# Will this change to a Trainium2 kernel pass its check?

The kernel runs 3 model parts in a row (bertl, olmo1, exaone) on the 8 cores of one Trainium2 chip. It is written with Tile and Bass and kept as a source tree under src/, which a build step joins into one file. The check builds it, runs it in the instruction-level simulator with the race detector on, and compares the outputs with a reference. The source before the change passes.

## The change

~~~diff
--- a/src/bertl/ffn.py
+++ b/src/bertl/ffn.py
@@ -1,26 +1,31 @@
 from src.bertl.config import A, B, CHUNKS
 from src.common.base import ACT, P
 from src.common.order import end
-def up(k, name):
+def up(k, name, chunk):
     nc, t, g = k.nc, k.t, A if name == "A" else B
     made, done = k.pe[0], k.ac[0]
     hid, n, blocks = t[f"b_hid{name}"], 8 * g.tok, g.width // P
-    tiles = [[(q * blocks + b, f"b_xg{chunk}", (b % 2) * P + q * g.tok) for b in range(2 * i, 2 * i + 2) for q in range(g.parts)] for i, chunk in enumerate(CHUNKS[name])]
-    order = [(j, x) for x in tiles[0] for j in range(4)] if len(tiles) > 1 else []
-    order += [(j, x) for j in range(4) for x in tiles[-1]]
-    left = [8] * 4
-    with k.section(f"b_up{name}") as ends:
-        for i, (j, (kt, xg, at)) in enumerate(order):
-            ins = nc.tensor.matmul(k.bank[j][:, 0:n], t["b_wup"][:, kt, j::4], t[xg][:, :, at : at + g.tok], start=left[j] == 8, stop=left[j] == 1)
-            left[j] -= 1
-            if name == "A" and not i:
-                k.pe[1].up(ins)
-            if not left[j]:
+    xg, last = t[f"b_xg{name}{chunk}"], chunk == len(CHUNKS[name]) - 1
+    tiles = [(q * blocks + 2 * chunk + b, b * P + q * g.tok) for b in range(2) for q in range(g.parts)]
+    def step(j, i):
+        kt, at = tiles[i]
+        return nc.tensor.matmul(k.bank[j][:, 0:n], t["b_wup"][:, kt, j::4], xg[:, :, at : at + g.tok], start=not chunk and not i, stop=last and i == len(tiles) - 1)
+    with k.section(f"b_up{name}{chunk}") as ends:
+        if last:
+            for j in range(4):
+                for i in range(len(tiles)):
+                    ins = step(j, i)
                 made.up(ins)
                 nc.scalar.wait_ge(made.sem, j + 1)
                 done.up(nc.scalar.activation(hid[:, j, :], k.bank[j][:, 0:n], ACT.Gelu_apprx_tanh, bias=t["b_bup"][:, j : j + 1], scale=1.0))
-        end(ends, made, *(t[f"b_xg{chunk}"] for chunk in CHUNKS[name]), t["b_wup"])
-        end(ends, done, hid, t["b_bup"], *k.bank[0:4])
+            end(ends, done, hid, t["b_bup"], *k.bank[0:4])
+        else:
+            made.up(step(0, 0))
+            for i, j in [(i, j) for i in range(len(tiles)) for j in range(4)][1:]:
+                ins = step(j, i)
+            made.up(ins)
+            end(ends, made, *k.bank[0:4])
+        end(ends, made, xg, t["b_wup"])
 def down(k, name):
     nc, t, g = k.nc, k.t, A if name == "A" else B
     made, by_ve, by_ac = k.pe[1], k.ve[0], k.ac[1]
--- a/src/bertl/out.py
+++ b/src/bertl/out.py
@@ -2,25 +2,28 @@
 from src.common import rows, vectors
 from src.common.order import end
 BANKS = {"A": (0, 1, 2, 7), "B": (6, 4, 5)}
-def project(k):
+def residual(k):
     nc, t, made = k.nc, k.t, k.pe[0]
-    with k.section("b_project") as ends:
+    with k.section("b_residual") as ends:
         for name, g in GROUPS:
             bank, own = k.bank[BANKS[name][0]], slice(0, 64) if name == "A" else slice(64, 96)
             for q in range(g.parts):
                 nc.tensor.matmul(bank[q * g.tok : (q + 1) * g.tok, 0 : g.width], t["ident"][own, own], t["b_xo"][own, q * g.width : (q + 1) * g.width], start=True, stop=False, skip_group_check=True)
-            vectors.add(k, bank, t[f"b_vec{name}"][:, VECTORS.index("b_o"), :], g.parts, g.width)
+            made.up(vectors.add(k, bank, t[f"b_vec{name}"][:, VECTORS.index("b_o"), :], g.parts, g.width))
+            end(ends, made, bank, t[f"b_vec{name}"], t[f"sel{g.parts}"])
+        end(ends, made, t["b_xo"], t["ident"])
+def project(k):
+    nc, t, made = k.nc, k.t, k.pe[0]
+    with k.section("b_project") as ends:
         for name, g in GROUPS:
             col = 0 if name == "A" else 64
             bank = k.bank[BANKS[name][0]]
             for r in range(8):
                 for q in range(g.parts):
                     ins = nc.tensor.matmul(bank[q * g.tok : (q + 1) * g.tok, 0 : g.width], t["b_got"][:, r, col : col + g.tok], t[f"b_wo{r // 2}"][:, r % 2, q * g.width : (q + 1) * g.width], start=False, stop=r == 7, skip_group_check=True)
-                if not r and name == "A":
-                    k.pe[1].up(ins)
             made.up(ins)
-            end(ends, made, bank, t[f"b_vec{name}"], t[f"sel{g.parts}"])
-        end(ends, made, t["b_got"], t["b_xo"], t["ident"], *(t[f"b_wo{i}"] for i in range(4)))
+            end(ends, made, bank)
+        end(ends, made, t["b_got"], *(t[f"b_wo{i}"] for i in range(4)))
 def spread(k, names):
     jobs = [(k.t[f"b_{v}{n}"], k.t[f"b_vec{n}"], k.t[f"b_vec{n}"][:, VECTORS.index(v), :], g.parts) for v in names for n, g in GROUPS]
     vectors.spread(k, "b_spread" + names[0], jobs, (4, 5))
--- a/src/olmo1/close.py
+++ b/src/olmo1/close.py
@@ -2,20 +2,20 @@
 from src.common.order import after, end
 def target(k, name, half):
     return k.t[f"o_allB{half}"][:, 0, :] if name == "B" else k.t["o_y1A"][:]
-def run(k, name, half):
+def run(k, name, halves):
     nc, t = k.nc, k.t
     pe, ve = k.pe[3], k.ve[3]
-    bank, src = k.bank[7 if name == "A" else 4], t[f"o_yg{half}"][:].rearrange("p r (b c) -> p r b c", c=32)
-    part = slice(64 * half, 64 * half + 64)
-    with k.section(f"o_close{name}{half}") as ends:
+    bank = k.bank[7 if name == "A" else 4]
+    src = [t[f"o_yg{h}"][:].rearrange("p r (b c) -> p r b c", c=32) for h in range(2)]
+    part = slice(64 * halves[0], 64 * halves[-1] + 64)
+    with k.section(f"o_close{name}{halves[0]}") as ends:
         for b in range(4):
             for r in range(8):
-                for q in range(2):
-                    to = bank[64 * half + q * 32 : 64 * half + q * 32 + 32, b * P : (b + 1) * P]
-                    ins = nc.tensor.matmul(to, src[:, r, 4 * q + b, :], t["ident"][:], start=r == 0, stop=r == 7)
+                for q in range(2 * halves[0], 2 * halves[-1] + 2):
+                    ins = nc.tensor.matmul(bank[q * 32 : q * 32 + 32, b * P : (b + 1) * P], src[q // 2][:, r, (4 * q + b) % 8, :], t["ident"][:], start=r == 0, stop=r == 7)
         pe.up(ins)
         after(nc.vector, pe)
-        ve.up(nc.vector.tensor_tensor(target(k, name, half)[part, :], bank[part, :], t[f"o_x1{name}"][part, :], ALU.add))
-        end(ends, pe, t[f"o_yg{half}"], t["ident"])
-        end(ends, ve, t[f"o_allB{half}" if name == "B" else "o_y1A"], bank, t[f"o_x1{name}"])
+        ve.up(nc.vector.tensor_tensor(target(k, name, halves[0])[part, :], bank[part, :], t[f"o_x1{name}"][part, :], ALU.add))
+        end(ends, pe, *(t[f"o_yg{h}"] for h in halves), t["ident"])
+        end(ends, ve, t[f"o_allB{halves[0]}" if name == "B" else "o_y1A"], bank, t[f"o_x1{name}"])
 
--- a/src/olmo1/ffn.py
+++ b/src/olmo1/ffn.py
@@ -10,15 +10,18 @@
         for i in range(8):
             ins = step(k, name, n, j, bank, chunk, i)
     return ins
+def gates_begin(k, name):
+    made = k.pe[1]
+    with k.section(f"o_gates{name}0") as ends:
+        made.up(step(k, name, "g", 0, k.bank[0], 0, 0))
+        for i, j in [(i, j) for i in range(8) for j in range(4)][1:]:
+            ins = step(k, name, "g", j, k.bank[j], 0, i)
+        made.up(ins)
+        end(ends, made, *(k.t[f"o_wg{i}"] for i in range(0, 8, 2)), k.t[f"o_hg{name}0"], *k.bank[0:4])
 def gates(k, name):
     nc, t = k.nc, k.t
     made, acted = k.pe[0], k.ac[0]
-    with k.section(f"o_gates{name}") as ends:
-        for i in range(8):
-            for j in range(4):
-                ins = step(k, name, "g", j, k.bank[j], 0, i)
-                if not i and not j:
-                    k.pe[1].up(ins)
+    with k.section(f"o_gates{name}1") as ends:
         for j in range(8):
             if j >= 4:
                 nc.tensor.wait_ge(acted.sem, j - 3)
--- a/src/olmo1/fold.py
+++ b/src/olmo1/fold.py
@@ -2,7 +2,7 @@
 from src.common.order import end
 def run(k, n):
     nc, t = k.nc, k.t
-    raw, col = t[f"o_raw{n}"], 256 * "qkv".index(n)
+    raw, out = t[f"o_raw{n}"], t[f"o_wf{n}"]
     half, whole = k.ac[2], k.ve[2]
     with k.section(f"o_fold{n}") as ends:
         for u in range(8):
@@ -11,6 +11,6 @@
                 nc.scalar.wait_ge(whole.sem, u - 3)
             half.up(nc.scalar.activation(tmp, raw[:, u, :], ACT.Copy, scale=t["cols"][:, u : u + 1]))
             nc.vector.wait_ge(half.sem, u + 1)
-            whole.up(nc.vector.scalar_tensor_tensor(t["o_wf"][:, u, col : col + 256], raw[:, 8 + u, :], t["cols"][:, 8 + u : 9 + u], tmp, ALU.mult, ALU.add))
-        end(ends, whole, raw, t["o_wf"], t["o_fold"], t["cols"])
+            whole.up(nc.vector.scalar_tensor_tensor(out[:, u, :], raw[:, 8 + u, :], t["cols"][:, 8 + u : 9 + u], tmp, ALU.mult, ALU.add))
+        end(ends, whole, raw, out, t["o_fold"], t["cols"])
 
--- a/src/olmo1/plan.py
+++ b/src/olmo1/plan.py
@@ -3,7 +3,7 @@
 def table():
     raw = (("q", 119, "b_up", "b_close"), ("k", 139, "b_up", "b_close"), ("v", 131, "b_close", "o_enter"))
     rows = [(f"o_raw{n}", at * KB, (P, 16, 256), BF, first, last) for n, at, first, last in raw]
-    rows += [("o_wf", 163 * KB, (P, 8, 768), BF, "b_out", "o_qkv"), ("o_fold", 127 * KB, (P, 4, 256), F32, "b_out", "o_enter")]
+    rows += [*((f"o_wf{n}", (163 + 4 * i) * KB, (P, 8, 256), BF, "b_out", "o_qkv") for i, n in enumerate("qkv")), ("o_fold", 127 * KB, (P, 4, 256), F32, "b_out", "o_enter")]
     rows += [(f"o_cs{i}", (179 + i) * KB, (P, 4, P), BF, "start", "b_flip") for i in range(2)]
     rows += [("vecs", 181 * KB, (48, P), BF, "start", "b_flip"), ("cols", 205 * KB + 512, (P, 48), F32, "b_flip", "end")]
     rows += [("o_cst", 193 * KB, (P, 2, 512), BF, "b_flip", "o_qkv")]
--- a/src/olmo1/qkv.py
+++ b/src/olmo1/qkv.py
@@ -7,7 +7,7 @@
     made, swapped, valued, _ = k.pe
     raw, out_v = k.ac[0], k.ac[1]
     first, turned = k.ve[0], k.ve[1]
-    wf, cst = t["o_wf"], t["o_cst"]
+    cst = t["o_cst"]
     rope = t["o_rope"]
     qbank, sbank, vbank = [k.bank[i] for i in (0, 1, 4, 5)], [k.bank[i] for i in (6, 7)], [k.bank[i] for i in (2, 3)]
     with k.section("o_qkv") as ends:
@@ -15,16 +15,15 @@
             return [(4 * q + 2 * chunk + b, b * 128 + q * 64) for b in range(2) for q in range(2)]
         def project(u, chunk):
             h, n = TURNED[u]
-            col = (0 if n == "q" else 256) + 128 * h
             for i, (kt, at) in enumerate(tiles(chunk)):
-                ins = nc.tensor.matmul(qbank[u][:], wf[:, kt, col : col + 128], t[f"o_ng{chunk}"][:, :, at : at + 64], start=not chunk and not i, stop=bool(chunk) and i == 3)
+                ins = nc.tensor.matmul(qbank[u][:], t[f"o_wf{n}"][:, kt, 128 * h : 128 * h + 128], t[f"o_ng{chunk}"][:, :, at : at + 64], start=not chunk and not i, stop=bool(chunk) and i == 3)
             return ins
         def values(i, chunk):
             for r in range(4):
                 part = slice(r % 2 * 64, r % 2 * 64 + 64)
                 for j, (kt, at) in enumerate(tiles(chunk)):
                     first = not chunk and not j and r < 2
-                    ins = nc.tensor.matmul(vbank[i][part, r // 2 * 256 : r // 2 * 256 + 256], t[f"o_ng{chunk}"][:, 4 * i + r, at : at + 64], wf[:, kt, 512:768], start=first, stop=bool(chunk) and j == 3, skip_group_check=True)
+                    ins = nc.tensor.matmul(vbank[i][part, r // 2 * 256 : r // 2 * 256 + 256], t[f"o_ng{chunk}"][:, 4 * i + r, at : at + 64], t["o_wfv"][:, kt, :], start=first, stop=bool(chunk) and j == 3, skip_group_check=True)
             return ins
         def swap(u):
             nc.tensor.wait_ge(raw.sem, u + 1)
@@ -67,7 +66,7 @@
             k.ve[2].up(second)
             nc.vector.wait_ge(k.ve[2].sem, u + 1)
             turned.up(nc.vector.tensor_tensor(t[f"o_{n}{h}"][:], rope[:, 2, :], rope[:, 3, :], ALU.add))
-        end(ends, swapped, t["o_ng0"], t["o_ng1"], wf, t["swap"])
+        end(ends, swapped, t["o_ng0"], t["o_ng1"], *(t[f"o_wf{n}"] for n in "qkv"), t["swap"])
         end(ends, raw, *qbank)
         end(ends, out_v, t["o_v"], *vbank)
         end(ends, turned, rope, cst, *sbank, *(t[f"o_{n}{h}"] for h, n in TURNED))
--- a/src/schedule.py
+++ b/src/schedule.py
@@ -30,11 +30,11 @@
     bridge(k, 7, 14)
     b_flip.run(k)
     b_attend.run(k)
-    o_tables.run(k)
-    bridge(k, 7, 10)
     with meeting(k, [t["b_got"]]) as m:
         scatter(m, 0, t["b_got"][:], t["b_mix"][:])
     b_out.spread(k, ("g_a", "b_a"))
+    b_out.residual(k)
+    bridge(k, 7, 8)
     b_out.project(k)
     with meeting(k, [t[f"b_xg{c}"] for c in ("A0", "A1", "B0")]) as m:
         for i, (n, g) in enumerate(GROUPS):
@@ -43,14 +43,16 @@
                 gather(m, 2 * i + j, t[f"b_xg{c}"][:], t[f"b_x1t{c}"][:])
             if n == "A":
                 b_out.spread(k, ("g_m", "b_m"))
-                bridge(k, 3, 14)
-                o_loads.projections(k, "qk", gate=(k.pe[1], 1))
+                o_tables.run(k)
+                bridge(k, 3, 10)
+                o_loads.projections(k, "qk", gate=(k.pe[0], 1))
                 o_loads.output(k, 0, 4)
-                b_ffn.up(k, "A")
+                b_ffn.up(k, n, 0)
+        b_ffn.up(k, "A", 1)
     with meeting(k, [t["b_ygA"], t["b_ygB"]]) as m:
         for i, n in enumerate("AB"):
             if i:
-                b_ffn.up(k, n)
+                b_ffn.up(k, n, 0)
             b_ffn.down(k, n)
             scatter(m, i, t[f"b_yg{n}"][:], t[f"b_yp{n}"][:])
             o_fold.run(k, "qk"[i])
@@ -61,9 +63,9 @@
         o_enter.run(k)
         for c in range(2):
             gather(m, c, t[f"o_ng{c}"][:], t[f"o_nt{c}"][:])
+    o_fold.run(k, "v")
     b_close.run(k, "B")
     o_enter.residual(k)
-    o_fold.run(k, "v")
     bridge(k, 7, 8)
 def olmo1(k):
     t = k.t
@@ -88,12 +90,13 @@
             for c in range(2):
                 gather(m, 2 * i + c, t[f"o_hg{n}{c}"][:], t[f"o_ht{n}{c}"][:])
             if n == "A":
+                o_loads.hidden(k, "g", (1, 3, 5, 7), gate=(k.pe[0], 1), piece=512)
                 e_keys.run(k)
-                o_loads.hidden(k, "g", (1, 3, 5, 7), gate=(k.pe[1], 1))
-                o_loads.hidden(k, "u", range(8))
+                o_loads.hidden(k, "u", range(8), gate=(k.pe[1], 1))
                 o_loads.down(k)
                 e_loads.queries(k)
-                o_ffn.gates(k, "A")
+                o_ffn.gates_begin(k, n)
+    o_ffn.gates(k, "A")
     o_ffn.ups(k, "A")
     for n, g in GROUPS:
         store_y0(k, g, 256 if n == "A" else 0, t[f"b_y0{n}"], y0[n])
@@ -123,29 +126,28 @@
 def group_b(k):
     t = k.t
     e_loads.small(k)
-    o_ffn.gate_up(k, "B", 0, 4)
-    o_close.run(k, "A", 0)
-    o_close.run(k, "A", 1)
+    o_ffn.gate_up(k, "B", 0, 3)
+    o_close.run(k, "A", (0, 1))
     with meeting(k, [t["e_xg"]], "e") as m:
         e_qkv.enter(k)
         gather(m, 0, t["e_xg"][:], t["e_xs"][:])
     e_loads.past(k, "v", gate=(k.pe[0], 1))
     e_loads.tiles(k, "e_wo", "exaone_w_o")
-    o_ffn.gate_up(k, "B", 4, 7)
+    o_ffn.gate_up(k, "B", 3, 6)
     e_qkv.run(k)
-    o_ffn.gate_up(k, "B", 7, 10)
+    o_ffn.gate_up(k, "B", 6, 10)
     e_attend.turn(k)
     e_attend.scores(k)
     e_loads.tiles(k, "e_wg", "exaone_w_gate")
     e_loads.up(k, 0, 3)
-    o_ffn.gate_up(k, "B", 10, 14)
+    o_ffn.gate_up(k, "B", 10, 13)
     e_attend.flip(k)
     e_attend.mix(k)
     e_loads.up(k, 3, 4)
     with meeting(k, [t["e_parts0"]], "e") as m:
         e_out.partial(k, "a", "e_wo", 2, "e_mT")
         gather(m, 0, t["e_parts0"][:], t["e_part"][:])
-    o_ffn.gate_up(k, "B", 14, 16)
+    o_ffn.gate_up(k, "B", 13, 16)
     with meeting(k, [t["o_allA"]], "first_A") as m:
         send_rows(k, m, 0)
     e_loads.tiles(k, "e_wd", "exaone_w_down", gate=(k.pe[3], 1))
@@ -164,7 +166,7 @@
         gather(m, 0, t["e_parts1"][:], t["e_part"][:])
     with meeting(k, [t["o_yg1"]]) as m:
         o_ffn.down(k, "B", 10, 14)
-        o_close.run(k, "B", 0)
+        o_close.run(k, "B", (0,))
         o_ffn.down(k, "B", 14, 16)
         scatter(m, 0, t["o_yg1"][:], t["o_yp1"][:])
     with meeting(k, [t["o_allB0"], t["o_allB1"]], "first_B") as m:
@@ -172,7 +174,7 @@
         store_rows(k, "B", (0, 1))
         e_out.total(k, "m", "e_parts1")
         e_out.add_norm(k, "m", 32)
-        o_close.run(k, "B", 1)
+        o_close.run(k, "B", (1,))
         send_rows(k, m, 1, 1)
     e_close.run(k)
     k.stores.put(k.outs[2][:, :], t["e_row"][:].rearrange("i h p c -> i (h p c)"))
~~~

## Review

The diff moves o_tables.run, splits b_ffn.up and o_ffn.gates, and changes which semaphore gates several loads in src/schedule.py. The first question is what stands around those hunks before the change: which bridges, meetings and loads lie in the order.

~~~text
$ cat -n src/schedule.py | sed -n '1,80p'
1	from src.bertl import attend as b_attend, close as b_close, ffn as b_ffn, flip as b_flip, loads as b_loads, out as b_out
2	from src.bertl import plan as b_plan
3	from src.bertl.config import CHUNKS, GROUPS
4	from src.common import consts
5	from src.common.base import BF
6	from src.common.exchange import gather, meeting, scatter
7	from src.common.first import Stores, to_first
8	from src.common.warm import bridge
9	from src.exaone import attend as e_attend, close as e_close, ffn as e_ffn, keys as e_keys, loads as e_loads, out as e_out
10	from src.exaone import plan as e_plan, qkv as e_qkv
11	from src.olmo1 import attend as o_attend, close as o_close, enter as o_enter, ffn as o_ffn, fold as o_fold, loads as o_loads, out as o_out
12	from src.olmo1 import plan as o_plan, qkv as o_qkv, tables as o_tables
13	LIFE = ["start", "b_flip", "b_qkv", "b_attend", "b_out", "b_up", "b_down", "b_close", "o_enter", "o_qkv", "o_attend", "o_out", "e_keys"]
14	LIFE += ["o_ffnA", "o_closeA", "e_qkv", "e_attend", "e_flip", "e_mix", "o_upB", "e_out", "e_norm", "e_ffn", "o_downB", "o_closeB", "e_close", "end"]
15	def place(k, arena):
16	    for table in (consts.table("start", "end"), b_plan.table(), o_plan.table(), e_plan.table()):
17	        arena.place(table, LIFE)
18	def run(k):
19	    k.stores = Stores(k)
20	    bertl(k)
21	    olmo1(k)
22	    group_b(k)
23	def bertl(k):
24	    t = k.t
25	    b_loads.first(k)
26	    consts.make(k.nc, t)
27	    b_loads.vectors(k)
28	    o_loads.first(k)
29	    b_loads.second(k, gate=(k.pe[2], 2))
30	    bridge(k, 7, 14)
31	    b_flip.run(k)
32	    b_attend.run(k)
33	    o_tables.run(k)
34	    bridge(k, 7, 10)
35	    with meeting(k, [t["b_got"]]) as m:
36	        scatter(m, 0, t["b_got"][:], t["b_mix"][:])
37	    b_out.spread(k, ("g_a", "b_a"))
38	    b_out.project(k)
39	    with meeting(k, [t[f"b_xg{c}"] for c in ("A0", "A1", "B0")]) as m:
40	        for i, (n, g) in enumerate(GROUPS):
41	            b_out.norm(k, n, g)
42	            for j, c in enumerate(CHUNKS[n]):
43	                gather(m, 2 * i + j, t[f"b_xg{c}"][:], t[f"b_x1t{c}"][:])
44	            if n == "A":
45	                b_out.spread(k, ("g_m", "b_m"))
46	                bridge(k, 3, 14)
47	                o_loads.projections(k, "qk", gate=(k.pe[1], 1))
48	                o_loads.output(k, 0, 4)
49	                b_ffn.up(k, "A")
50	    with meeting(k, [t["b_ygA"], t["b_ygB"]]) as m:
51	        for i, n in enumerate("AB"):
52	            if i:
53	                b_ffn.up(k, n)
54	            b_ffn.down(k, n)
55	            scatter(m, i, t[f"b_yg{n}"][:], t[f"b_yp{n}"][:])
56	            o_fold.run(k, "qk"[i])
57	    o_loads.projections(k, "v", gate=(k.pe[1], 1))
58	    o_loads.output(k, 4, 5)
59	    b_close.run(k, "A")
60	    with meeting(k, [t["o_ng0"], t["o_ng1"]]) as m:
61	        o_enter.run(k)
62	        for c in range(2):
63	            gather(m, c, t[f"o_ng{c}"][:], t[f"o_nt{c}"][:])
64	    b_close.run(k, "B")
65	    o_enter.residual(k)
66	    o_fold.run(k, "v")
67	    bridge(k, 7, 8)
68	def olmo1(k):
69	    t = k.t
70	    o_loads.gain(k)
71	    o_loads.output(k, 5, 16, gate=(k.pe[3], 1))
72	    o_loads.hidden(k, "g", (0, 2, 4, 6), piece=512)
73	    o_qkv.run(k)
74	    y0 = {n: k.nc.dram_tensor(f"y0{n}", [8, 128, g.width], BF) for n, g in GROUPS}
75	    with meeting(k, list(y0.values()), "first0") as m:
76	        for i, n in enumerate("AB"):
77	            to_first(k, m, i, y0[n][:, :, :], lambda r: [(y0[n][r, :, :], t[f"b_y0{n}"][:])])
78	    o_attend.run(k)
79	    with meeting(k, [t["o_got"]]) as m:
80	        scatter(m, 0, t["o_got"][:].rearrange("p r h c -> p r (h c)"), t["o_mix"][:].rearrange("p s h c -> p s (h c)"))
~~~

The printed lines show o_tables.run at line 33 between b_attend.run and the b_got meeting, o_loads.projections "qk" gated on pe[1] at line 47, and LIFE at lines 13-14. The diff moves o_tables.run past that meeting, in front of a load gated on pe[0]. Which tiles, engines and semaphores does src/olmo1/tables.py use?

~~~text
$ cat -n src/olmo1/tables.py | sed -n '1,60p'
1	from src.common.base import ALU, BF, P
2	from src.common.order import end
3	def run(k):
4	    nc, t = k.nc, k.t
5	    pe, ve = k.pe[0], k.ve[0]
6	    cst = t["o_cst"]
7	    with k.section("o_tables") as ends:
8	        bank, other = k.bank[6][:].bitcast(BF), k.bank[7][:].bitcast(BF)
9	        for i in range(2):
10	            for b in range(4):
11	                ins = nc.tensor.transpose(bank[:, (4 * i + b) * P : (4 * i + b + 1) * P], t[f"o_cs{i}"][:, b, :], t["ident"][:])
12	        pe.up(ins)
13	        pe.up(nc.tensor.transpose(other[:, 0:48], t["vecs"][:], t["ident"][0:48, 0:48]))
14	        nc.vector.wait_ge(pe.sem, 1)
15	        nc.vector.tensor_copy(cst[:, 0, :], bank[:, 0:512])
16	        nc.vector.tensor_scalar(cst[0:64, 1, :], bank[0:64, 512:1024], -1.0, None, ALU.mult)
17	        ve.up(nc.vector.tensor_copy(cst[64:128, 1, :], bank[64:128, 512:1024]))
18	        nc.vector.wait_ge(pe.sem, 2)
19	        ve.up(nc.vector.tensor_copy(t["cols"][:], other[:, 0:48]))
20	        end(ends, pe, t["o_cs0"], t["o_cs1"], t["vecs"], t["ident"])
21	        end(ends, ve, cst, t["cols"], k.bank[6], k.bank[7])
~~~

The lines printed so far name gates, sections and counts without showing how they are set. The diff calls k.section, end, after and up, and passes gate= to loads. In which files below src/common are section, end, gate, meeting and up defined, and which lines name clear or gate?

~~~text
$ grep -rnE '^ *(def|class) |clear|gate' src/common
src/common/first.py:4:def to_first(k, cc, i, recv, sends):
src/common/first.py:16:class Stores:
src/common/first.py:17:    def __init__(self, k):
src/common/first.py:19:    def put(self, out, src):
src/common/warm.py:3:def fill(k, bank, n):
src/common/warm.py:8:def bridge(k, bank, n):
src/common/arena.py:4:class Arena:
src/common/arena.py:5:    def __init__(self, k, stack):
src/common/arena.py:10:    def place(self, table, life):
src/common/arena.py:19:def _product(shape):
src/common/stream.py:2:class Stream:
src/common/stream.py:3:    def __init__(self, k):
src/common/stream.py:6:    def feed(self, name, loads, queue=None, gate=None, piece=65536):
src/common/stream.py:12:                if gate and not i:
src/common/stream.py:13:                    queue.wait_ge(gate[0].sem, gate[0].past + gate[0].n + gate[1])
src/common/order.py:2:class Count:
src/common/order.py:3:    def __init__(self, tc, name):
src/common/order.py:5:    def up(self, ins, by=1):
src/common/order.py:9:class Kit:
src/common/order.py:10:    def __init__(self, tc, ins, outs):
src/common/order.py:17:    def section(self, name):
src/common/order.py:28:def end(ends, count, *tensors, at=None):
src/common/order.py:30:def after(engine, count):
src/common/rows.py:5:class Group:
src/common/rows.py:10:    def mean(self):
src/common/rows.py:12:def stats(k, z, g, tmp, bank, eps):
src/common/rows.py:29:def apply(k, out, z, mean, rstd, gain, bias, scratch):
src/common/rows.py:38:def flip(k, outs, src, banks, width):
src/common/consts.py:19:def table(first, last):
src/common/consts.py:21:def make(nc, t):
src/common/consts.py:22:    def fill(name, value):
src/common/consts.py:24:    def bands(name, steps, value):
src/common/consts.py:27:    def keep(name, pattern, op, value, base=0, mult=1):
src/common/vectors.py:4:def add(k, bank, rows, parts, width):
src/common/vectors.py:6:def spread(k, name, jobs, banks):
src/common/exchange.py:4:def meeting(k, recvs, stream=None):
src/common/exchange.py:7:def scatter(cc, i, recv, send):
src/common/exchange.py:10:def gather(cc, i, recv, send):
src/common/exchange.py:13:def gather_dram(cc, i, recv, send):
src/common/softmax.py:2:class Softmax:
(49 lines in all)
~~~

The tables lines show o_tables counting pe[0] and ve[0], reading o_cs0, o_cs1 and vecs, writing cst and cols, and using banks 6 and 7. The order.py hits at lines 2-30 and arena.py at 4-19 define counts and placement. What do all lines of src/common/order.py say on past, n, sections and release?

~~~text
$ grep -rnE . src/common/order.py
1:from contextlib import contextmanager
2:class Count:
3:    def __init__(self, tc, name):
4:        self.sem, self.n, self.past = tc.alloc_semaphore(name), 0, 0
5:    def up(self, ins, by=1):
6:        ins.then_inc(self.sem, by)
7:        self.n += by
8:        return self.n
9:class Kit:
10:    def __init__(self, tc, ins, outs):
11:        self.tc, self.nc, self.ins, self.outs = tc, tc.nc, ins, outs
12:        for name, n in (("pe", 4), ("ac", 4), ("ve", 5), ("po", 3)):
13:            setattr(self, name, [Count(tc, f"{name}{i}") for i in range(n)])
14:        self.counts = [*self.pe, *self.ac, *self.ve, *self.po]
15:        self.t = {}
16:    @contextmanager
17:    def section(self, name):
18:        for c in self.counts:
19:            c.past, c.n = c.past + c.n, 0
20:        ends, done = [], {}
21:        with self.tc.tile_critical(name=name, done=done):
22:            yield ends
23:            for c in self.counts:
24:                if c.n:
25:                    done[c.sem, c.n] = []
26:            for c, n, tensors in ends:
27:                done.setdefault((c.sem, n), []).extend(x[:] for x in tensors)
28:def end(ends, count, *tensors, at=None):
29:    ends.append((count, count.n if at is None else at, tensors))
30:def after(engine, count):
31:    engine.wait_ge(count.sem, count.n)
~~~

order.py answered: past accumulates across sections while line 19 sets n back to 0 as each section opens, nothing in those lines clears a semaphore, and end() hands tensors to tile_critical. Hazards: o_cs0, o_cs1 and vecs (life ends at b_flip in the diff) read in b_out; o_wfq, o_wfk, o_wfv bytes; banks held across residual, project, up and gates; gates on pe[0]. Which bytes and lives do all KB lines of src give?

~~~text
$ grep -rnE KB src
src/olmo1/plan.py:1:from src.common.arena import KB
src/olmo1/plan.py:5:    rows = [(f"o_raw{n}", at * KB, (P, 16, 256), BF, first, last) for n, at, first, last in raw]
src/olmo1/plan.py:6:    rows += [("o_wf", 163 * KB, (P, 8, 768), BF, "b_out", "o_qkv"), ("o_fold", 127 * KB, (P, 4, 256), F32, "b_out", "o_enter")]
src/olmo1/plan.py:7:    rows += [(f"o_cs{i}", (179 + i) * KB, (P, 4, P), BF, "start", "b_flip") for i in range(2)]
src/olmo1/plan.py:8:    rows += [("vecs", 181 * KB, (48, P), BF, "start", "b_flip"), ("cols", 205 * KB + 512, (P, 48), F32, "b_flip", "end")]
src/olmo1/plan.py:9:    rows += [("o_cst", 193 * KB, (P, 2, 512), BF, "b_flip", "o_qkv")]
src/olmo1/plan.py:10:    rows += [("o_n0", 96 * KB, (P, 512), BF, "b_close", "o_enter"), *((f"o_nt{i}", 97 * KB + 512 * i, (P, 256), BF, "b_close", "o_enter") for i in range(2))]
src/olmo1/plan.py:11:    rows += [(f"o_ng{i}", (175 + 4 * i) * KB, (P, 8, 256), BF, "o_enter", "o_qkv") for i in range(2)]
src/olmo1/plan.py:12:    rows += [("o_rope", 183 * KB, (P, 4, 512), BF, "o_qkv", "o_qkv")]
src/olmo1/plan.py:13:    rows += [(f"o_{n}{h}", (187 + 2 * h + i) * KB, (P, 512), BF, "o_qkv", "o_attend") for h in range(2) for i, n in enumerate("qk")]
src/olmo1/plan.py:14:    rows += [("o_v", 191 * KB, (P, 4, 256), BF, "o_qkv", "o_attend")]
src/olmo1/plan.py:15:    rows += [("o_p", 183 * KB, (P, 2, 2, 512), BF, "o_attend", "o_attend"), ("o_pT", 163 * KB, (P, 2, 2, 512), BF, "o_attend", "o_attend")]
src/olmo1/plan.py:16:    rows += [(f"o_r{h}", (195 + h) * KB, (P, 512), BF, "o_attend", "o_attend") for h in range(2)]
src/olmo1/plan.py:17:    rows += [("o_mix", 198 * KB, (P, 8, 2, 64), BF, "o_attend", "o_out"), ("o_got", 200 * KB, (P, 8, 2, 64), BF, "o_attend", "o_out")]
src/olmo1/plan.py:18:    rows += [("o_sm", 205 * KB + 704, (P, 2, 4), F32, "o_attend", "o_attend"), ("o_inv", 205 * KB + 736, (P, 4, 2), BF, "o_attend", "o_attend")]
src/olmo1/plan.py:19:    rows += [("o_st0", 205 * KB + 768, (P, 12), F32, "b_close", "o_enter")]
src/olmo1/plan.py:20:    rows += [(f"o_wo{i}", (99 + 4 * i) * KB, (P, 2048), BF, "b_up" if i < 4 else "b_close" if i < 5 else "o_qkv", "o_out") for i in range(16)]
src/olmo1/plan.py:21:    rows += [(f"o_wg{i}", (35 + 4 * i) * KB, (P, 2, 1024), BF, "o_qkv", "o_upB") for i in range(8)]
src/olmo1/plan.py:22:    rows += [(f"o_wu{i}", (67 + 4 * i) * KB, (P, 2, 1024), BF, "o_ffnA", "o_upB") for i in range(8)]
src/olmo1/plan.py:23:    rows += [(f"o_wd{j}", (99 + 4 * j) * KB, (P, 2048), BF, "o_ffnA", "o_downB") for j in range(8)]
src/olmo1/plan.py:24:    rows += [("o_gm", 175 * KB, (P, 512), BF, "o_attend", "o_out"), ("o_vec", 197 * KB, (4, 512), BF, "o_qkv", "o_out"), ("o_hid", 131 * KB, (P, 8, 256), BF, "o_ffnA", "o_downB")]
src/olmo1/plan.py:25:    rows += [("o_u", 195 * KB, (P, 512), F32, "o_out", "o_out")]
src/olmo1/plan.py:26:    rows += [("o_sgA", 163 * KB, (P, 8, 256), BF, "o_ffnA", "o_ffnA")]
src/olmo1/plan.py:27:    rows += [("o_sg", 163 * KB, (P, 2, 256), BF, "o_closeA", "o_upB")]
src/olmo1/plan.py:30:            (f"o_yd{n}", (202 + i) * KB, (P, 512), BF, "o_enter", "o_out"),
src/olmo1/plan.py:31:            (f"o_x1{n}", (167 + 2 * i) * KB, (P, 512), F32, "o_out", "o_close" + n),
src/olmo1/plan.py:32:            (f"o_h2{n}", (171 + i) * KB, (P, 512), BF, "o_out", "o_out"),
src/olmo1/plan.py:33:            *((f"o_ht{n}{c}", (173 + i) * KB + 512 * c, (P, 256), BF, "o_out", "o_ffnA") for c in range(2)),
src/olmo1/plan.py:34:            *((f"o_hg{n}{c}", (176 + 8 * i + 4 * c) * KB, (P, 8, 256), BF, "o_out", "o_ffnA" if n == "A" else "o_upB") for c in range(2)),
src/olmo1/plan.py:35:            (f"o_st{n}", 205 * KB + 832 + 64 * i, (P, 12), F32, "o_out", "o_out"),
src/olmo1/plan.py:37:    rows += [("o_y1A", 164 * KB, (P, 512), BF, "o_closeA", "end"), ("o_allA", 51 * KB, (P, 8, 512), BF, "e_out", "end")]
src/olmo1/plan.py:39:        rows += [(f"o_allB{i}", (59 + 16 * i) * KB, (P, 8, 512), BF, "e_out", "end")]
src/olmo1/plan.py:40:        rows += [(f"o_yp{i}", (135 + 4 * i) * KB, (P, 8, 256), BF, "o_ffnA", "o_closeB"), (f"o_yg{i}", (143 + 4 * i) * KB, (P, 8, 256), BF, "o_ffnA", "o_closeB")]
src/bertl/plan.py:2:from src.common.arena import KB
src/bertl/plan.py:5:    rows = [(f"b_x{i}", (99 + 2 * i) * KB, (P, 1024), BF, "start", "b_flip") for i in range(6)]
src/bertl/plan.py:6:    rows += [(f"b_xt{b}", (111 + 6 * b) * KB, (P, 8, 384), BF, "b_flip", "b_attend") for b in range(2)]
src/bertl/plan.py:7:    rows += [(f"b_w{n}", (123 + 2 * i) * KB, (P, 8, P), BF, "start", "b_attend") for i, n in enumerate("qkv")]
src/bertl/plan.py:9:        rows += [(f"b_{n}t{b}", 129 * KB + 768 * (2 * i + b), (P, 384), BF, "b_qkv", "b_attend") for i, n in enumerate("qk")]
src/bertl/plan.py:10:        rows += [(f"b_v{b}", 132 * KB + 768 * b, (P, 3, P), BF, "b_qkv", "b_attend")]
src/bertl/plan.py:11:        rows += [(f"b_r{b}", 145 * KB + 512 + 768 * b, (P, 384), BF, "b_attend", "b_attend")]
(81 lines in all)
~~~

Printed KB lines show o_cs0, o_cs1 and vecs ending at b_flip at 179 to 181 KB; the list stopped at 40 of 81, so other tenants stay open. New hazard: o_tables lines 8-19 use banks 6 and 7, and the diff's BANKS gives B bank 6. When does src/bertl/out.py's norm read that bank, and which counts does it raise?

~~~text
$ cat -n src/bertl/out.py | sed -n '1,50p'
1	from src.bertl.config import CHUNKS, EPS, GROUPS, VECTORS
2	from src.common import rows, vectors
3	from src.common.order import end
4	BANKS = {"A": (0, 1, 2, 7), "B": (6, 4, 5)}
5	def project(k):
6	    nc, t, made = k.nc, k.t, k.pe[0]
7	    with k.section("b_project") as ends:
8	        for name, g in GROUPS:
9	            bank, own = k.bank[BANKS[name][0]], slice(0, 64) if name == "A" else slice(64, 96)
10	            for q in range(g.parts):
11	                nc.tensor.matmul(bank[q * g.tok : (q + 1) * g.tok, 0 : g.width], t["ident"][own, own], t["b_xo"][own, q * g.width : (q + 1) * g.width], start=True, stop=False, skip_group_check=True)
12	            vectors.add(k, bank, t[f"b_vec{name}"][:, VECTORS.index("b_o"), :], g.parts, g.width)
13	        for name, g in GROUPS:
14	            col = 0 if name == "A" else 64
15	            bank = k.bank[BANKS[name][0]]
16	            for r in range(8):
17	                for q in range(g.parts):
18	                    ins = nc.tensor.matmul(bank[q * g.tok : (q + 1) * g.tok, 0 : g.width], t["b_got"][:, r, col : col + g.tok], t[f"b_wo{r // 2}"][:, r % 2, q * g.width : (q + 1) * g.width], start=False, stop=r == 7, skip_group_check=True)
19	                if not r and name == "A":
20	                    k.pe[1].up(ins)
21	            made.up(ins)
22	            end(ends, made, bank, t[f"b_vec{name}"], t[f"sel{g.parts}"])
23	        end(ends, made, t["b_got"], t["b_xo"], t["ident"], *(t[f"b_wo{i}"] for i in range(4)))
24	def spread(k, names):
25	    jobs = [(k.t[f"b_{v}{n}"], k.t[f"b_vec{n}"], k.t[f"b_vec{n}"][:, VECTORS.index(v), :], g.parts) for v in names for n, g in GROUPS]
26	    vectors.spread(k, "b_spread" + names[0], jobs, (4, 5))
27	def norm(k, name, g):
28	    nc, t = k.nc, k.t
29	    ve, pe = k.ve[3], k.pe[3]
30	    bank, sbank, *flips = (k.bank[i] for i in BANKS[name])
31	    z, x1, tmp = (t[f"b_{n}{name}"] for n in ("z", "x1", "st"))
32	    with k.section(f"b_norm{name}") as ends:
33	        rowz = bank[:, 0 : g.width]
34	        mean, rstd = rows.stats(k, rowz, g, tmp[:], sbank, EPS)
35	        rows.apply(k, x1[:], rowz, mean, rstd, t[f"b_g_a{name}"][:], t[f"b_b_a{name}"][:], z[:])
36	        outs = [t[f"b_x1t{n}"] for n in CHUNKS[name]]
37	        rows.flip(k, outs, x1[:], flips, g.width)
38	        for i, out in enumerate(reversed(outs)):
39	            end(ends, ve, out, at=ve.n - i)
40	        end(ends, ve, z, x1, tmp, bank, sbank, *flips, t[f"b_g_a{name}"], t[f"b_b_a{name}"], t["eps5"])
41	        end(ends, pe, t["ident"], t[g.mean])
42	        end(ends, k.po[2], t["half"])
~~~

out.py lines 30-40 show norm reading bank 6 for B, and norm B follows norm A in the loop of src/schedule.py lines 40-49, where the diff puts o_tables. The gates named in the diff remain open. Which lines of src place a gate, and which name pe[0] or pe[1] in bertl, olmo1 and exaone?

~~~text
$ grep -rnE 'gate=\(|k\.pe(\[[01]\]|$|\b[^\[0-9])' src
src/olmo1/tables.py:5:    pe, ve = k.pe[0], k.ve[0]
src/olmo1/ffn.py:15:    made, acted = k.pe[0], k.ac[0]
src/olmo1/ffn.py:21:                    k.pe[1].up(ins)
src/olmo1/ffn.py:36:    made, done = k.pe[0], k.ve[0]
src/olmo1/ffn.py:48:    made = {"g": k.pe[0], "u": k.pe[1]}
src/olmo1/qkv.py:7:    made, swapped, valued, _ = k.pe
src/olmo1/out.py:6:    nc, t, made = k.nc, k.t, k.pe[0]
src/olmo1/out.py:17:                    k.pe[1].up(ins)
src/bertl/flip.py:11:    flipped, by_ve, by_ac = k.pe[0], k.ve[0], k.ac[0]
src/bertl/close.py:21:                    k.pe[1].up(ins)
src/bertl/ffn.py:6:    made, done = k.pe[0], k.ac[0]
src/bertl/ffn.py:17:                k.pe[1].up(ins)
src/bertl/ffn.py:26:    made, by_ve, by_ac = k.pe[1], k.ve[0], k.ac[1]
src/bertl/out.py:6:    nc, t, made = k.nc, k.t, k.pe[0]
src/bertl/out.py:20:                    k.pe[1].up(ins)
src/schedule.py:29:    b_loads.second(k, gate=(k.pe[2], 2))
src/schedule.py:47:                o_loads.projections(k, "qk", gate=(k.pe[1], 1))
src/schedule.py:57:    o_loads.projections(k, "v", gate=(k.pe[1], 1))
src/schedule.py:71:    o_loads.output(k, 5, 16, gate=(k.pe[3], 1))
src/schedule.py:83:    e_loads.past(k, "k", gate=(k.pe[1], 1))
src/schedule.py:92:                o_loads.hidden(k, "g", (1, 3, 5, 7), gate=(k.pe[1], 1))
src/schedule.py:132:    e_loads.past(k, "v", gate=(k.pe[0], 1))
src/schedule.py:151:    e_loads.tiles(k, "e_wd", "exaone_w_down", gate=(k.pe[3], 1))
src/exaone/keys.py:5:    flipped, by_ve, by_ac = k.pe[0], k.ve[0], k.ac[0]
~~~

The grep listed the gates; among the lines it listed, src/exaone/keys.py:5 names pe[0], and src/bertl/close.py:21 and src/bertl/ffn.py:26 name pe[1]. The diff runs o_fold "v" before b_close B, so the "v" load's gate matters. For which group does src/bertl/close.py raise pe[1]?

~~~text
$ cat -n src/bertl/close.py | sed -n '1,45p'
1	from src.bertl.config import A, B, EPS, VECTORS
2	from src.common import rows, vectors
3	from src.common.base import P
4	from src.common.order import after, end
5	def run(k, name):
6	    nc, t, g = k.nc, k.t, A if name == "A" else B
7	    ve, pe = k.ve[3], k.pe[3]
8	    bank, sbank = (k.bank[i] for i in ((0, 1) if name == "A" else (3, 4)))
9	    z, y0, tmp = (t[f"b_{n}{name}"] for n in ("z", "y0", "st"))
10	    src = t[f"b_yg{name}"][:].rearrange("p r (b c) -> p r b c", c=g.tok)
11	    with k.section(f"b_close{name}") as ends:
12	        nc.tensor.matmul(bank[:, 0 : g.width], t["ident"][:], t[f"b_x1{name}"][:], start=True, stop=False, skip_group_check=True)
13	        vectors.add(k, bank, t[f"b_vec{name}"][:, VECTORS.index("b_down"), :], g.parts, g.width)
14	        blocks = g.width // P
15	        for b in range(blocks):
16	            for r in range(8):
17	                for q in range(g.parts):
18	                    c = q * blocks + b
19	                    ins = nc.tensor.matmul(bank[q * g.tok : (q + 1) * g.tok, b * P : (b + 1) * P], src[:, r, c, :], t["ident"][:], start=False, stop=r == 7, skip_group_check=True)
20	                if not r and not b:
21	                    k.pe[1].up(ins)
22	        pe.up(ins)
23	        after(nc.vector, pe)
24	        rowz = bank[:, 0 : g.width]
25	        mean, rstd = rows.stats(k, rowz, g, tmp[:], sbank, EPS)
26	        rows.apply(k, y0[:], rowz, mean, rstd, t[f"b_g_m{name}"][:], t[f"b_b_m{name}"][:], z[:])
27	        end(ends, ve, z, y0, tmp, bank, sbank, t[f"b_g_m{name}"], t[f"b_b_m{name}"], t["eps5"])
28	        end(ends, pe, t[f"b_yg{name}"], t["ident"], t[g.mean], t[f"b_x1{name}"], t[f"b_vec{name}"], t[f"sel{g.parts}"])
29	        end(ends, k.po[2], t["half"])
~~~

The diff passes the result of vectors.add to made.up in the new b_residual, and order.py line 6 calls then_inc on it. This open hazard is decided in src/common/vectors.py. Does add return an instruction, and which banks and counts does spread use?

~~~text
$ cat -n src/common/vectors.py | sed -n '1,30p'
1	from src.common.base import BF, P
2	from src.common.order import end
3	SEL = {2: "sel2", 4: "sel4"}
4	def add(k, bank, rows, parts, width):
5	    return k.nc.tensor.matmul(bank[:, 0:width], k.t[SEL[parts]][:], rows, start=False, stop=False, skip_group_check=True)
6	def spread(k, name, jobs, banks):
7	    nc, made, done = k.nc, k.pe[2], k.ac[2]
8	    with k.section(name) as ends:
9	        for i, (dst, src, rows, parts) in enumerate(jobs):
10	            bank, width = k.bank[banks[i % len(banks)]], dst.shape[1]
11	            if i >= len(banks):
12	                nc.tensor.wait_ge(done.sem, i - len(banks) + 1)
13	            made.up(nc.tensor.matmul(bank[:, 0:width], k.t[SEL[parts]][:], rows, start=True, stop=True))
14	            nc.scalar.wait_ge(made.sem, i + 1)
15	            done.up(nc.scalar.copy(dst[:], bank[:, 0:width]))
16	            end(ends, done, dst)
17	            end(ends, made, src, k.t[SEL[parts]])
18	        end(ends, done, *(k.bank[b] for b in banks[: len(jobs)]))
~~~

Printed KB lines left the tenants of 179 to 182 KB open, because the list ended inside src/bertl/plan.py at line 11. The moved o_tables still reads o_cs0, o_cs1 and vecs there. Which bertl tiles lie at those bytes, and in which lives?

~~~text
$ cat -n src/bertl/plan.py | sed -n '1,60p'
1	from src.bertl.config import GROUPS, SPREAD
2	from src.common.arena import KB
3	from src.common.base import BF, F32, P
4	def table():
5	    rows = [(f"b_x{i}", (99 + 2 * i) * KB, (P, 1024), BF, "start", "b_flip") for i in range(6)]
6	    rows += [(f"b_xt{b}", (111 + 6 * b) * KB, (P, 8, 384), BF, "b_flip", "b_attend") for b in range(2)]
7	    rows += [(f"b_w{n}", (123 + 2 * i) * KB, (P, 8, P), BF, "start", "b_attend") for i, n in enumerate("qkv")]
8	    for b in range(2):
9	        rows += [(f"b_{n}t{b}", 129 * KB + 768 * (2 * i + b), (P, 384), BF, "b_qkv", "b_attend") for i, n in enumerate("qk")]
10	        rows += [(f"b_v{b}", 132 * KB + 768 * b, (P, 3, P), BF, "b_qkv", "b_attend")]
11	        rows += [(f"b_r{b}", 145 * KB + 512 + 768 * b, (P, 384), BF, "b_attend", "b_attend")]
12	        rows += [(f"b_pT{b}", 136 * KB + 512 + 4608 * b, (P, 2, 3, 384), BF, "b_attend", "b_attend")]
13	    rows += [("b_p", 133 * KB + 512, (P, 2, 2, 384), BF, "b_attend", "b_attend"), ("b_sm", 192 * KB + 512, (P, 2, 4), F32, "b_attend", "b_attend"), ("b_inv", 192 * KB + 544, (P, 6, 2), BF, "b_attend", "b_attend")]
14	    rows += [(f"b_wo{i}", (147 + 4 * i) * KB, (P, 2, 1024), BF, "start", "b_out") for i in range(4)]
15	    for i, n in enumerate(SPREAD):
16	        rows += [(f"b_{n}A", (183 + i) * KB, (P, 512), BF, "b_attend", "b_close"), (f"b_{n}B", 187 * KB + 512 * i, (P, 256), BF, "b_attend", "b_close")]
17	    rows += [("b_vecA", 3 * KB, (2, 6, 512), BF, "start", "b_close"), ("b_vecB", 9 * KB, (4, 6, 256), BF, "start", "b_close")]
18	    rows += [("b_xo", 189 * KB, (96, 1024), BF, "start", "b_out")]
19	    rows += [(f"b_b{n}", 192 * KB + 32 * i, (P, 4 if n == "up" else 1), F32, "start", "b_down") for i, n in enumerate(("q", "k", "up"))]
20	    rows += [("b_bv", 192 * KB + 256, (P, P), BF, "start", "b_attend")]
21	    rows += [("b_mix", 199 * KB + 512, (P, 8, 96), BF, "b_attend", "b_out"), ("b_got", 201 * KB, (P, 8, 96), BF, "b_attend", "b_out")]
22	    rows += [("b_wup", 35 * KB, (P, 8, 512), BF, "start", "b_down"), ("b_wdn", 43 * KB, (P, 4, 1024), BF, "start", "b_down")]
23	    for n, g in GROUPS:
24	        a = n == "A"
25	        size = g.width * 2
26	        rows += [
27	            (f"b_z{n}", (195 if a else 197) * KB, (P, g.width), F32, "b_out", "b_close"),
28	            (f"b_hid{n}", (63 if a else 67) * KB, (P, 4, 8 * g.tok), BF, "b_up", "b_down"),
29	            (f"b_x1{n}", 93 * KB + (0 if a else 1024), (P, g.width), BF, "b_out", "b_close"),
30	            (f"b_st{n}", 98 * KB + (0 if a else 64), (P, 12), F32, "b_out", "b_close"),
31	            (f"b_y0{n}", 204 * KB + (0 if a else 1024), (P, g.width), BF, "b_close", "o_out"),
32	        ]
33	    for i, n in enumerate(("A0", "A1", "B0")):
34	        rows += [(f"b_x1t{n}", 94 * KB + 512 * (i + 1), (P, 256), BF, "b_out", "b_up"), (f"b_xg{n}", (51 + 4 * i) * KB, (P, 8, 256), BF, "b_out", "b_down")]
35	    for i, (n, g) in enumerate(GROUPS):
36	        rows += [(f"b_yp{n}", (69 + 8 * i) * KB, (P, 8, 8 * g.tok), BF, "b_down", "b_close")]
37	        rows += [(f"b_yg{n}", (81 + 8 * i) * KB, (P, 8, 8 * g.tok), BF, "b_down", "b_close")]
38	    return rows
~~~

vectors.add returns the matmul (line 5); close.py line 21 raises pe[1] for A and B, so o_fold "v" follows its gate; bertl/plan.py lists no tile at 179 to 182 KB. Open: gates_begin keeps sums in banks 0 to 3 while the second group of the o_hg meeting runs. Which banks does src/olmo1/out.py use?

~~~text
$ cat -n src/olmo1/out.py | sed -n '1,60p'
1	from src.common import rows, vectors
2	from src.common.order import after, end
3	from src.olmo1.config import EPS, G
4	BANKS = {"A": (0, 1, 2, 5), "B": (6, 4, 7, 5)}
5	def project(k):
6	    nc, t, made = k.nc, k.t, k.pe[0]
7	    with k.section("o_project") as ends:
8	        for name in "AB":
9	            nc.tensor.matmul(k.bank[BANKS[name][0]][:], t["ident"][:], t[f"o_yd{name}"][:], start=True, stop=False, skip_group_check=True)
10	        for name, col in (("A", 0), ("B", 32)):
11	            bank = k.bank[BANKS[name][0]]
12	            for i in range(16):
13	                h, r = divmod(i, 8)
14	                for q in range(4):
15	                    ins = nc.tensor.matmul(bank[q * 32 : q * 32 + 32, :], t["o_got"][:, r, h, col : col + 32], t[f"o_wo{2 * r + h}"][:, q * 512 : q * 512 + 512], start=False, stop=i == 15, skip_group_check=True)
16	                if not i and name == "A":
17	                    k.pe[1].up(ins)
18	            made.up(ins)
19	            end(ends, made, bank, t[f"o_yd{name}"])
20	        end(ends, made, t["o_got"], t["ident"], *(t[f"o_wo{i}"] for i in range(16)))
21	def spread(k):
22	    vectors.spread(k, "o_spread", [(k.t["o_gm"], k.t["o_vec"], k.t["o_vec"][:], G.parts)], (7,))
23	def norm(k, name):
24	    nc, t = k.nc, k.t
25	    ve, pe, kept = k.ve[3], k.pe[3], k.ac[3]
26	    bank, sbank, *flips = (k.bank[i] for i in BANKS[name])
27	    x1, h2, tmp = (t[f"o_{n}{name}"] for n in ("x1", "h2", "st"))
28	    with k.section(f"o_norm{name}") as ends:
29	        mean, rstd = rows.stats(k, bank[:], G, tmp[:], sbank, EPS)
30	        rows.apply(k, h2[:], bank[:], mean, rstd, t["o_gm"][:], None, t["o_u"][:])
31	        after(nc.scalar, ve)
32	        kept.up(nc.scalar.copy(x1[:], bank[:]))
33	        rows.flip(k, [t[f"o_ht{name}0"], t[f"o_ht{name}1"]], h2[:], flips, 512)
34	        end(ends, ve, t[f"o_ht{name}0"], at=ve.n - 1)
35	        end(ends, ve, h2, tmp, t[f"o_ht{name}1"], sbank, *flips, t["o_u"], t["o_gm"], t["eps6"])
36	        end(ends, kept, x1, bank)
37	        end(ends, pe, t["ident"], t["mean4"])
38	        end(ends, k.po[2], t["half"])
~~~

out.py of olmo1 shows norm B on banks 6, 4, 7 and 5, so sums in banks 0 to 3 are untouched by it. Open: bank 6 between b_project and b_norm B. How are the banks created, what is loaded into o_cs0, o_cs1, and how do rows.stats and rows.apply read z?

~~~text
$ grep -rnE 'bank = |PSUM|o_cs|\bz\b' src
src/olmo1/tables.py:6:    cst = t["o_cst"]
src/olmo1/tables.py:11:                ins = nc.tensor.transpose(bank[:, (4 * i + b) * P : (4 * i + b + 1) * P], t[f"o_cs{i}"][:, b, :], t["ident"][:])
src/olmo1/tables.py:20:        end(ends, pe, t["o_cs0"], t["o_cs1"], t["vecs"], t["ident"])
src/olmo1/plan.py:7:    rows += [(f"o_cs{i}", (179 + i) * KB, (P, 4, P), BF, "start", "b_flip") for i in range(2)]
src/olmo1/plan.py:9:    rows += [("o_cst", 193 * KB, (P, 2, 512), BF, "b_flip", "o_qkv")]
src/olmo1/ffn.py:84:            bank = k.bank[i % 4]
src/olmo1/loads.py:7:            load(out=t[f"o_cs{i}"][:, :, h * 64 : h * 64 + 64], in_=I[f"olmo1_{n}"][:, :].rearrange("(t p) e -> p t e", p=P))
src/olmo1/attend.py:9:    nc, t, bank = k.nc, k.t, k.bank
src/olmo1/qkv.py:10:    wf, cst = t["o_wf"], t["o_cst"]
src/olmo1/qkv.py:12:    qbank, sbank, vbank = [k.bank[i] for i in (0, 1, 4, 5)], [k.bank[i] for i in (6, 7)], [k.bank[i] for i in (2, 3)]
src/olmo1/out.py:11:            bank = k.bank[BANKS[name][0]]
src/bertl/flip.py:14:            bank = k.bank[i][:].bitcast(BF)
src/bertl/close.py:8:    bank, sbank = (k.bank[i] for i in ((0, 1) if name == "A" else (3, 4)))
src/bertl/close.py:9:    z, y0, tmp = (t[f"b_{n}{name}"] for n in ("z", "y0", "st"))
src/bertl/close.py:26:        rows.apply(k, y0[:], rowz, mean, rstd, t[f"b_g_m{name}"][:], t[f"b_b_m{name}"][:], z[:])
src/bertl/close.py:27:        end(ends, ve, z, y0, tmp, bank, sbank, t[f"b_g_m{name}"], t[f"b_b_m{name}"], t["eps5"])
src/bertl/ffn.py:31:            bank = k.bank[4 + c % 4]
src/bertl/attend.py:17:    nc, t, bank = k.nc, k.t, k.bank
src/bertl/out.py:15:            bank = k.bank[BANKS[name][0]]
src/bertl/out.py:31:    z, x1, tmp = (t[f"b_{n}{name}"] for n in ("z", "x1", "st"))
src/bertl/out.py:35:        rows.apply(k, x1[:], rowz, mean, rstd, t[f"b_g_a{name}"][:], t[f"b_b_a{name}"][:], z[:])
src/bertl/out.py:40:        end(ends, ve, z, x1, tmp, bank, sbank, *flips, t[f"b_g_a{name}"], t[f"b_b_a{name}"], t["eps5"])
src/common/arena.py:9:        k.bank = [nc.alloc_psum_tensor(f"bank{i}", [P, 512], F32) for i in range(8)]
src/common/rows.py:12:def stats(k, z, g, tmp, bank, eps):
src/common/rows.py:15:    ve.up(nc.vector.bn_stats(st, z))
src/common/rows.py:29:def apply(k, out, z, mean, rstd, gain, bias, scratch):
src/common/rows.py:31:    ve.up(nc.vector.scalar_tensor_tensor(scratch, z, mean, gain, ALU.subtract, ALU.mult))
src/common/softmax.py:37:        bank = self.tbank[u % 2][:].bitcast(BF)
src/exaone/attend.py:9:        bank = k.bank[5][:].bitcast(BF)
src/exaone/attend.py:79:    bank = k.bank[4]
src/exaone/qkv.py:8:        bank = k.bank[5][:].bitcast(BF)
src/exaone/qkv.py:21:        bank = k.bank[4]
src/exaone/out.py:7:    bank = k.bank[5]
src/exaone/out.py:20:    bank = k.bank[6]
src/exaone/keys.py:9:            bank = banks[u % 4][:].bitcast(BF)
~~~

The last lines show the banks as eight fixed F32 tensors (src/common/arena.py:9) and bn_stats and apply reading z (src/common/rows.py:15 and 31), so norm B reads bank 6 after o_tables has transposed into it; loads.py:7 fills o_cs, contents named from I only. What does the check report on the changed kernel?

## Verdict

1. The change moves o_tables.run from before the b_got meeting (schedule.py:33) into the "A" branch after b_norm A, ahead of b_norm B.
2. Bank 6 weighs most. BANKS gives B banks 6, 4, 5 (bertl/out.py:4). b_residual and b_project leave B's sum in bank 6, and norm B reads it (lines 30-35, rows.py:15 and 31). tables.py:8-12 transposes eight 128-column BF blocks into bank 6: 8 x 128 x 2 bytes = 2048 = 512 x 4 bytes, the whole bank (arena.py:9). Before, o_tables preceded b_project. Now it replaces the sum. Both sections name bank 6 in end(), so likely ordered: no race, a wrong value. Table entries are likely finite, so likely no NaN.
3. Bank 7 also belongs to A, whose norm comes earlier.
4. o_cs0, o_cs1, vecs (179-181 KB): bertl/plan.py:5-36 puts nothing there; o_ng1 enters at o_enter. Constants and exaone plans were not read: open, light.
5. Gate "qk": o_tables' pe[0] increments precede it; up A0 raises the next. Gate "v": close.py:21 raises pe[1] for A, before o_fold "v". Hidden "g" on pe[0] has keys.py:5; the keys' loads were not read: open, light.
6. Held banks 0-3: norm B uses 6, 4, 5 in bertl and 6, 4, 7, 5 in olmo1/out.py:4. vectors.add returns its matmul (vectors.py:5).
7. Outcome: wrong values.

Forecast: wrong values.

## The check

~~~text
tile_stack_bertl_olmo1_exaone.py: 41 modules, 1648 lines
Relative error of output 0 in the simulator: 7.799e-01
Relative error of output 1 in the simulator: 6.203e-03
Relative error of output 2 in the simulator: 9.229e-03
E   AssertionError: relative error 7.799378e-01 > 2e-2 in output 0
E   assert 0.7799377781121845 < 0.02
1 failed
~~~

## Finding the cause

The check reported a relative error of 7.799e-01 for output 0, while outputs 1 and 2 stayed near 1e-2; that fits a damaged bertl group. A cure would give o_tables another bank than 6. Which banks do bridge and fill use, and what do their sections name, in all lines of src/common/warm.py?

~~~text
$ grep -rnE . src/common/warm.py
1:from src.common.base import P
2:from src.common.order import end
3:def fill(k, bank, n):
4:    zero = k.t["zero"]
5:    for _ in range(n):
6:        ins = k.nc.tensor.matmul(bank[:], zero[:].to_broadcast([P, P]), zero[:].to_broadcast([P, 512]), start=True, stop=True, skip_group_check=True)
7:    return ins
8:def bridge(k, bank, n):
9:    with k.section("warm") as ends:
10:        k.pe[2].up(fill(k, k.bank[bank], n))
11:        end(ends, k.pe[2], k.bank[bank], k.t["zero"])
~~~

The printed diff moves o_tables.run into the "A" branch, but src/ now holds the changed schedule. Which order do the lines from bridge to b_close have now?

~~~text
$ cat -n src/schedule.py | sed -n '30,70p'
30	    bridge(k, 7, 14)
31	    b_flip.run(k)
32	    b_attend.run(k)
33	    with meeting(k, [t["b_got"]]) as m:
34	        scatter(m, 0, t["b_got"][:], t["b_mix"][:])
35	    b_out.spread(k, ("g_a", "b_a"))
36	    b_out.residual(k)
37	    bridge(k, 7, 8)
38	    b_out.project(k)
39	    with meeting(k, [t[f"b_xg{c}"] for c in ("A0", "A1", "B0")]) as m:
40	        for i, (n, g) in enumerate(GROUPS):
41	            b_out.norm(k, n, g)
42	            for j, c in enumerate(CHUNKS[n]):
43	                gather(m, 2 * i + j, t[f"b_xg{c}"][:], t[f"b_x1t{c}"][:])
44	            if n == "A":
45	                b_out.spread(k, ("g_m", "b_m"))
46	                o_tables.run(k)
47	                bridge(k, 3, 10)
48	                o_loads.projections(k, "qk", gate=(k.pe[0], 1))
49	                o_loads.output(k, 0, 4)
50	                b_ffn.up(k, n, 0)
51	        b_ffn.up(k, "A", 1)
52	    with meeting(k, [t["b_ygA"], t["b_ygB"]]) as m:
53	        for i, n in enumerate("AB"):
54	            if i:
55	                b_ffn.up(k, n, 0)
56	            b_ffn.down(k, n)
57	            scatter(m, i, t[f"b_yg{n}"][:], t[f"b_yp{n}"][:])
58	            o_fold.run(k, "qk"[i])
59	    o_loads.projections(k, "v", gate=(k.pe[1], 1))
60	    o_loads.output(k, 4, 5)
61	    b_close.run(k, "A")
62	    with meeting(k, [t["o_ng0"], t["o_ng1"]]) as m:
63	        o_enter.run(k)
64	        for c in range(2):
65	            gather(m, c, t[f"o_ng{c}"][:], t[f"o_nt{c}"][:])
66	    o_fold.run(k, "v")
67	    b_close.run(k, "B")
68	    o_enter.residual(k)
69	    bridge(k, 7, 8)
70	def olmo1(k):
~~~

The check's summary showed output 0 alone above the limit of 2e-2. The question is whether check.log adds any other complaint, such as a second error, a race or an uninitialized read, to that relative error.

~~~text
$ grep -rnE 'rror|Race|uninit|conflict|warn|output' check.log
29:E   AssertionError: relative error 7.799378e-01 > 2e-2 in output 0
~~~

rows.stats and rows.apply were seen at lines 15 and 31 through a grep only. The norm of group A has to be done with a bank before o_tables can take it. Which banks do stats, apply and flip write, and which engines read them, in src/common/rows.py?

~~~text
$ cat -n src/common/rows.py | sed -n '10,60p'
10	    def mean(self):
11	        return f"mean{self.parts}"
12	def stats(k, z, g, tmp, bank, eps):
13	    nc, t, ve, pe, po = k.nc, k.t, k.ve[3], k.pe[3], k.po[2]
14	    st, mv, m, r = tmp[:, 0:6], tmp[:, 6:8], tmp[:, 8:10], tmp[:, 10:11]
15	    ve.up(nc.vector.bn_stats(st, z))
16	    after(nc.vector, ve)
17	    ve.up(nc.vector.bn_aggr(mv, st))
18	    after(nc.vector, ve)
19	    ve.up(nc.vector.scalar_tensor_tensor(mv[:, 1:2], mv[:, 0:1], mv[:, 0:1], mv[:, 1:2], ALU.mult, ALU.add))
20	    after(nc.tensor, ve)
21	    pe.up(nc.tensor.matmul(bank[:, 0:2], t[g.mean][:], mv, start=True, stop=True))
22	    after(nc.vector, pe)
23	    ve.up(nc.vector.tensor_tensor(m, bank[:, 0:2], t[eps][:], ALU.add))
24	    after(nc.vector, ve)
25	    ve.up(nc.vector.scalar_tensor_tensor(r, m[:, 0:1], m[:, 0:1], m[:, 1:2], ALU.mult, ALU.subtract, reverse1=True))
26	    after(nc.gpsimd, ve)
27	    po.up(nc.gpsimd.tensor_tensor(r, r, t["half"][:], ALU.pow))
28	    return m[:, 0:1], r
29	def apply(k, out, z, mean, rstd, gain, bias, scratch):
30	    nc, ve = k.nc, k.ve[3]
31	    ve.up(nc.vector.scalar_tensor_tensor(scratch, z, mean, gain, ALU.subtract, ALU.mult))
32	    after(nc.vector, ve)
33	    after(nc.vector, k.po[2])
34	    if bias is None:
35	        ve.up(nc.vector.tensor_scalar(out, scratch, rstd, None, ALU.mult))
36	    else:
37	        ve.up(nc.vector.scalar_tensor_tensor(out, scratch, rstd, bias, ALU.mult, ALU.add))
38	def flip(k, outs, src, banks, width):
39	    nc, t, ve, pe = k.nc, k.t, k.ve[3], k.pe[3]
40	    n = width // len(outs)
41	    after(nc.tensor, ve)
42	    for i, (out, bank) in enumerate(zip(outs, banks)):
43	        to = bank[:].bitcast(src.dtype)
44	        for at in range(0, n, 128):
45	            ins = nc.tensor.transpose(to[:, at : at + 128], src[:, i * n + at : i * n + at + 128], t["ident"][:])
46	        pe.up(ins)
47	    for i, (out, bank) in enumerate(zip(outs, banks)):
48	        nc.vector.wait_ge(pe.sem, pe.n - len(outs) + 1 + i)
49	        ve.up(nc.vector.tensor_copy(out[:], bank[:].bitcast(src.dtype)[:, 0:n]))
~~~

warm.py showed bridge filling just the bank it is passed; schedule.py lines 40-50 confirmed o_tables between norm A and norm B; check.log held no race or uninitialized complaint in the matched lines; rows.py line 21 uses A's bank 1 inside norm A. Does moving the table transposes from bank 6 to bank 1 bring output 0 within the limit?

The message names a relative error of 7.799378e-01 in output 0 and nothing else. src/schedule.py line 46, set by the change, runs o_tables.run after b_out.norm of A and before b_out.norm of B in the next pass of the loop at line 40. BANKS in src/bertl/out.py gives B bank 6 for its sum: b_residual and b_project accumulate it there, and b_norm B reads it. In between, src/olmo1/tables.py lines 8-12 transpose eight blocks of 128 BF columns into bank 6, which is 2048 bytes per partition and the whole bank. Norm B, which reads 256 F32 columns (512 BF columns), therefore normalises pairs of o_cs0 entries, likely with the accesses properly ordered, since both sections name bank 6 in end(). The order is legal and the value is wrong.

~~~diff
--- a/src/olmo1/tables.py
+++ b/src/olmo1/tables.py
@@ -5,7 +5,7 @@
     pe, ve = k.pe[0], k.ve[0]
     cst = t["o_cst"]
     with k.section("o_tables") as ends:
-        bank, other = k.bank[6][:].bitcast(BF), k.bank[7][:].bitcast(BF)
+        bank, other = k.bank[1][:].bitcast(BF), k.bank[7][:].bitcast(BF)
         for i in range(2):
             for b in range(4):
                 ins = nc.tensor.transpose(bank[:, (4 * i + b) * P : (4 * i + b + 1) * P], t[f"o_cs{i}"][:, b, :], t["ident"][:])
@@ -18,5 +18,5 @@
         nc.vector.wait_ge(pe.sem, 2)
         ve.up(nc.vector.tensor_copy(t["cols"][:], other[:, 0:48]))
         end(ends, pe, t["o_cs0"], t["o_cs1"], t["vecs"], t["ident"])
-        end(ends, ve, cst, t["cols"], k.bank[6], k.bank[7])
+        end(ends, ve, cst, t["cols"], k.bank[1], k.bank[7])
 
~~~

The check likely passes: bank 1 is group A's statistics bank, finished when b_norm A ends, and b_ffn.up takes it afterwards, behind the table copies that end() names. Output 0 likely falls to about 1e-2 or below, and outputs 1 and 2 likely keep 6.203e-03 and 9.229e-03.

~~~text
tile_stack_bertl_olmo1_exaone.py: 41 modules, 1648 lines
Relative error of output 0 in the simulator: 3.507e-03
Relative error of output 1 in the simulator: 6.203e-03
Relative error of output 2 in the simulator: 9.229e-03
1 passed
~~~

The fix was run again with one part left out at a time (lines of the changed kernel):
- src/olmo1/tables.py:8: needed; without it: E   concourse._compat.FailWithoutRetryException: tile_critical(done=...) section critical_1010_o_tables (traced at src/common/order.py:21): no instruction of the body reads or writes bank1: name an ac
- src/olmo1/tables.py:21: needed; without it: E   concourse._compat.FailWithoutRetryException: tile_critical(done=...) section critical_1010_o_tables (traced at src/common/order.py:21): no instruction of the body reads or writes bank6: name an ac

## Why

The change moves o_tables.run in src/schedule.py from before b_out.project to between the norms of groups A and B. At that point bank 6 holds group B's sum, accumulated by b_residual and b_project, and b_norm B has yet to read it. In src/olmo1/tables.py the eight transposes of 128 BF columns fill all 2048 bytes per partition of bank 6, so the norm reads table entries instead. The check reported a relative error of 7.799e-01 in output 0; with the transposes and the matching end() entry moved to bank 1, it was 3.507e-03 and the check passed. Here, o_tables writing bank 6 between group B's projection and its norm failed, while writing bank 6 before that sum began (the source before the change), or bank 1 after group A's norm, held.

Read before the verdict: src/schedule.py:1-80, src/olmo1/tables.py:1-60, src/bertl/out.py:1-50, src/bertl/close.py:1-45, src/common/vectors.py:1-30, src/bertl/plan.py:1-60, src/olmo1/out.py:1-60.
